# Will this change to a Trainium2 kernel pass its check?

The kernel runs 3 model parts in a row (mamba780, stable3, mt5d) on the 8 cores of one Trainium2 chip. It is written with Tile and Bass and kept as a source tree under src/, which a build step joins into one file. The check builds it, runs it in the instruction-level simulator with the race detector on, and compares the outputs with a reference. The source before the change passes.

## The change

~~~diff
--- a/src/common/exchange.py
+++ b/src/common/exchange.py
@@ -9,10 +9,8 @@
     def send(self, mine):
         cc = self.handle
         cc.remote_dma_broadcast_einops(self.every, mine, remote_sem=cc.sems[0], repeat="R p f -> S p R f")
-        trigger = cc.last_trigger
         cc.wait_inc(cc.sems[0], ARRIVALS, acquire=[self.every])
         self.block.__exit__(None, None, None)
-        return trigger
 def gather(k, every, mine):
-    return Gather(k, every).send(mine)
+    Gather(k, every).send(mine)
 
--- a/src/common/stream.py
+++ b/src/common/stream.py
@@ -4,8 +4,8 @@
     def __init__(self, k, lists):
         self.k, self.waiting = k, [load for loads in lists for load in loads]
         self.held = None
-    def hold(self, trigger):
-        self.held = trigger
+    def hold(self, arrived):
+        self.held = arrived
     def reach(self, stage):
         order, rows = self.k.arena.order, self.k.arena.rows
         later = []
@@ -14,7 +14,7 @@
                 piece = PIECE if name.startswith("s_") else None
                 load = self.k.nc.sync.dma_start(out=self.k[name][index], in_=source, max_dma_last_dim=piece)
                 if self.held is not None:
-                    follow(self.k, load, self.held, "bulk load after a send")
+                    follow(self.k, load, self.held, "bulk load after a gather")
                     self.held = None
             else:
                 later.append((name, index, source))
--- a/src/mamba780/outproj.py
+++ b/src/mamba780/outproj.py
@@ -7,11 +7,12 @@
     return exchange.Gather(k, k["m_all"][:].bitcast(F32))
 def project(k, gather):
     nc, every = k.nc, k["m_all"]
-    k.stream.hold(gather.send(k["m_pack"][:].bitcast(F32)))
+    gather.send(k["m_pack"][:].bitcast(F32))
     nc.scalar.preload_act_table_set("natural_log_exp_and_others")
     pe.warm(k, 1, k["m_pack"][:, :CH], WARM)
     total = k["m_rms"][:]
-    nc.vector.tensor_reduce(out=total, in_=every[:].bitcast(F32)[:, :, CH // 2], axis=AX.X, op=ALU.add)
+    arrived = nc.vector.tensor_reduce(out=total, in_=every[:].bitcast(F32)[:, :, CH // 2], axis=AX.X, op=ALU.add)
+    k.stream.hold(arrived)
     inverse_root(k, total, total, 1.0 / INNER, EPS)
     ps = k.bank(0, (P, OUT), F32, "m_ps_out")
     pe.chain(k, ps[:], [(every[:, r, c * T : (c + 1) * T], k["m_wo"][:, r * CC + c, :]) for r in range(8) for c in range(CC)])
@@ -21,7 +22,6 @@
     for n, (a, b) in enumerate(PARTS):
         nc.vector.bn_stats(out=stat[:, 6 * n : 6 * n + 6], in_=out[:, a:b])
 def hand_over(k, every):
-    send = exchange.gather(k, every[:].bitcast(F32), k["m_out"][:].bitcast(F32))
-    k.stream.hold(send)
-    k.nc.sync.dma_start(out=k.outs[0][:, :].rearrange("p (r n) -> p r n", r=8), in_=every[:, :, :OUT])
+    exchange.gather(k, every[:].bitcast(F32), k["m_out"][:].bitcast(F32))
+    k.nc.gpsimd.dma_start(out=k.outs[0][:, :].rearrange("p (r n) -> p r n", r=8), in_=every[:, :, :OUT])
 
--- a/src/mamba780/plan.py
+++ b/src/mamba780/plan.py
@@ -3,10 +3,10 @@
 ROWS = [
     ("m_x", (P, D), BF16, "boot", "mamba_norm"),
     ("m_xs", (P, OUT), BF16, "boot", "mamba_out"),
-    ("m_small", (1, 3 * HEADS), BF16, "boot", "mamba_norm"),
+    ("m_small", (1, 3 * HEADS), BF16, "boot", "mamba_in"),
     ("m_ga", (P, KC), BF16, "boot", "mamba_norm"),
-    ("m_go", (CC, P), BF16, "boot", "mamba_norm"),
-    ("m_taps", (TAPS, UC * P), BF16, "boot", "mamba_norm"),
+    ("m_go", (CC, P), BF16, "boot", "mamba_in"),
+    ("m_taps", (TAPS, UC * P), BF16, "boot", "mamba_in"),
     ("m_wdt", (P, KC, HEADS), BF16, "boot", "mamba_in"),
     ("m_wu", (P, KC, UC * P), BF16, "boot", "mamba_in"),
     ("m_wz", (P, KC, CH), BF16, "boot", "mamba_in"),
@@ -17,9 +17,9 @@
     ("m_ht", (P, KC, T), BF16, "mamba_norm", "mamba_in"),
     ("m_vec", (P, 3 * HEADS), F32, "mamba_norm", "mamba_decay"),
     ("m_gcol", (P, CC), F32, "mamba_norm", "mamba_mix"),
-    ("m_tcol", (P, UC, TAPS), BF16, "mamba_norm", "mamba_norm"),
+    ("m_tcol", (P, UC, TAPS), BF16, "mamba_norm", "mamba_in"),
     ("m_diag", (P, UC, TAPS, P), BF16, "mamba_norm", "mamba_conv"),
-    ("m_scol", (P, CC), F32, "mamba_norm", "mamba_norm"),
+    ("m_scol", (P, CC), F32, "mamba_norm", "mamba_in"),
     ("m_sdiag", (P, CC, P), BF16, "mamba_norm", "mamba_mix"),
     ("m_ut", (P, UC, T + 4), BF16, "boot", "mamba_conv"),
     ("m_gate", (P, CC, T), F32, "mamba_in", "mamba_mix"),
--- a/src/schedule.py
+++ b/src/schedule.py
@@ -18,10 +18,10 @@
     pe.warm(k, 7, k["ones"][:], 36)
     gather = mamba_out.open_gather(k)
     k.enter("mamba_norm")
-    mamba_norm.vectors(k)
     mamba_norm.norm(k)
     k.enter("mamba_in")
     dt = inproj.steps(k)
+    mamba_norm.vectors(k)
     k.enter("mamba_decay")
     decay.step_sizes(k, dt)
     decay.fades(k)
@@ -39,8 +39,8 @@
     mamba_out.hand_over(k, k["s_y0"])
 def stable(k):
     stable_norm.vectors(k)
+    stable_norm.norm(k)
     k.enter("stable_norm")
-    stable_norm.norm(k)
     stable_norm.plain_row(k)
     k.enter("stable_qkv")
     qkv.residual(k)
--- a/src/stable3/config.py
+++ b/src/stable3/config.py
@@ -12,7 +12,7 @@
 EPS = 1e-6
 GROUP = 8
 OCTETS = 16
-FOLD = (1, 2)
+RUN = 10
 HALF = 64
 VALUES = OCTETS * GROUP * E + 64
 SHARDS = {
--- a/src/stable3/norm.py
+++ b/src/stable3/norm.py
@@ -19,7 +19,7 @@
     nc, stat, mean = k.nc, k["s_stat"], k["s_mean"]
     sent = k["s_y0"][:].bitcast(F32)[:, :, OUT // 2 :].rearrange("p r (n s) -> p r n s", n=2)
     parts = stat[:, :16].rearrange("p (r n) s -> p r n s", n=2)
-    nc.vector.tensor_copy(parts, sent)
+    k.stream.hold(nc.vector.tensor_copy(parts, sent))
     nc.vector.tensor_copy(stat[:, 16:], stat[:, :11])
     nc.vector.bn_aggr(out=mean[:, :2], in_=stat[:])
     inverse_root(k, mean[:, 2:3], mean[:, 1:2], 1.0, EPS)
--- a/src/stable3/outproj.py
+++ b/src/stable3/outproj.py
@@ -12,5 +12,5 @@
     exchange.gather(k, k["s_every"][:], k["s_out"][:])
 def store(k):
     every = k["s_every"]
-    k.nc.sync.dma_start(out=k.outs[1][:, :], in_=every[:].rearrange("p r n -> p (r n)"))
+    k.nc.gpsimd.dma_start(out=k.outs[1][:, :], in_=every[:].rearrange("p r n -> p (r n)"))
 
--- a/src/stable3/plan.py
+++ b/src/stable3/plan.py
@@ -1,6 +1,6 @@
 from src.common.base import BF16, F32, P, at
 from src.mamba780.config import SLOT
-from src.stable3.config import B, CH, D, E, FOLD, GROUP, HALF, HEADS, KC, OCTETS, S, TILES, TURN, VALUES, WIDE
+from src.stable3.config import B, CH, D, E, GROUP, HALF, HEADS, KC, OCTETS, S, TILES, TURN, VALUES, WIDE
 ROWS = [
     ("s_y0", (P, 8, SLOT), BF16, "mamba_hand", "stable_norm"),
     ("s_x2", (P, D), BF16, "stable_norm", "stable_qkv"),
@@ -8,16 +8,16 @@
     ("s_turn", (1, 2 * TURN), BF16, "boot", "stable_norm"),
     ("s_wq", (P, KC, CH), BF16, "boot", "stable_pairs"),
     ("s_wk", (P, KC, CH), BF16, "mamba_hand", "stable_t0"),
-    ("s_wv", (P, KC, CH), BF16, "mamba_hand", "stable_t0"),
+    ("s_wv", (P, KC, CH), BF16, "stable_norm", "stable_t0"),
     *((f"s_k{t}{a}", (P, HALF, E), BF16, "stable_norm", f"stable_t{t}") for t in range(TILES) for a in range(2)),
     *((f"s_v{t}", (P, VALUES), BF16, "stable_norm" if t < 2 else "stable_t1", f"stable_t{t}") for t in range(TILES)),
     ("s_wo", (E, 32, CH), BF16, "stable_t1", "stable_out"),
     ("s_gb", (P, 2, KC), F32, "mamba_norm", "stable_norm"),
     ("s_cs", (P, 2, 2 * TURN), F32, "mamba_norm", "stable_t0"),
-    ("s_stat", (P, 27, 6), F32, "stable_norm", "stable_norm"),
-    ("s_mean", (P, 4), F32, "stable_norm", "stable_norm"),
-    ("s_xn", (P, WIDE), BF16, "stable_norm", "stable_norm"),
-    ("s_ht", (P, KC, B), BF16, "stable_norm", "stable_t0"),
+    ("s_stat", (P, 27, 6), F32, "mamba_hand", "stable_norm"),
+    ("s_mean", (P, 4), F32, "mamba_hand", "stable_norm"),
+    ("s_xn", (P, WIDE), BF16, "mamba_hand", "stable_norm"),
+    ("s_ht", (P, KC, B), BF16, "mamba_hand", "stable_t0"),
     ("s_qkv", (B, 3, CH), BF16, "stable_pairs", "stable_t0"),
     ("s_res", (B, CH), BF16, "stable_qkv", "stable_out"),
     ("s_rot", (P, 2, TILES, 2 * TURN), F32, "stable_pairs", "stable_t0"),
@@ -26,7 +26,7 @@
     ("s_vn", (P, TILES, E), F32, "stable_t0", "stable_t2"),
     ("s_new", (P, TILES), F32, "stable_t0", "stable_t2"),
     *((f"s_prod{a}", (P, HALF, E), BF16, "stable_pairs", "stable_t2") for a in range(2)),
-    *((f"s_flat{a}", (P, E // FOLD[a], HALF), BF16, "stable_t0", "stable_t2") for a in range(2)),
+    ("s_s", (P, TILES, S), F32, "stable_t0", "stable_t2"),
     ("s_soft", (P, TILES, 8), F32, "stable_t0", "stable_t2"),
     ("s_p", (P, TILES, S), BF16, "stable_t0", "stable_t2"),
     *((f"s_{n}{a}", (P, GROUP, P), BF16, "stable_t0", "stable_t2") for n in ("pm", "pt") for a in range(2)),
--- a/src/stable3/qkv.py
+++ b/src/stable3/qkv.py
@@ -5,11 +5,11 @@
     pid = k.pid("sync")
     k.nc.sync.dma_start(out=k["s_res"][:], in_=k["s_x2"][FIRST : FIRST + B, ds(pid * CH, CH)])
 def project(k, n):
-    ps = k.bank(n, (B, CH), F32, "s_ps_qkv")
+    ps = k.bank(n + 1, (B, CH), F32, "s_ps_qkv")
     pe.chain(k, ps[:], [(k["s_ht"][:, c, :], k["s_w" + "qkv"[n]][:, c, :]) for c in range(KC)])
     k.nc.scalar.copy(k["s_qkv"][:, n, :], ps[:])
 def pairs(k, first, count):
-    ps = k.bank(3, (P, TILES, 512), F32, "s_ps_pair")
+    ps = k.bank(4, (P, TILES, 512), F32, "s_ps_pair")
     row = ps[:, :, : count * E].rearrange("p t (n e) -> p t n e", e=E)
     for t in range(TILES):
         pe.chain(k, row[:, t], [(k["pick"][:, t, h, :], k["s_qkv"][:, first : first + count, h * E : (h + 1) * E]) for h in range(HEADS)])
--- a/src/stable3/scores.py
+++ b/src/stable3/scores.py
@@ -1,23 +1,24 @@
 from src.common import pe
 from src.common.base import ALU, AX, F32, FN, P, spread
-from src.stable3.config import E, FOLD, HALF, S, SCALE
+from src.stable3.config import E, HALF, RUN, SCALE
 def scores(k, t):
     nc = k.nc
-    ps = k.bank(6, (P, S), F32, "s_ps_s")
     q = spread(k["s_q"][:, t, :], 1, HALF)
     for a in range(2):
-        prod, flat = k[f"s_prod{a}"], k[f"s_flat{a}"]
+        prod = k[f"s_prod{a}"]
         nc.vector.tensor_tensor(out=prod[:], in0=k[f"s_k{t}{a}"][:], in1=q, op=ALU.mult)
-        n = E
-        for _ in range(FOLD[a] - 1):
-            n //= 2
-            nc.vector.tensor_tensor(out=prod[:, :, :n], in0=prod[:, :, :n], in1=prod[:, :, n : 2 * n], op=ALU.add)
-        nc.scalar.copy(flat[:].rearrange("p e s -> p s e"), prod[:, :, :n])
-        pe.chain(k, ps[:, a * HALF : (a + 1) * HALF], [(k["ident"][:], flat[:, e, :]) for e in range(n)], first=a == 0)
-    return ps
+        ps = k.bank(2 * a, (P, 2, 512), F32, "s_ps_s")
+        part = HALF // 2
+        for g in range(2):
+            rows = prod[:, g * part : (g + 1) * part]
+            out = ps[:, g, : part * RUN].rearrange("p (s e) -> p s e", e=RUN)
+            pe.chain(k, out, [(k["ident"][:], rows[:, :, e : e + RUN]) for e in range(0, E, RUN)])
+        sums = k["s_s"][:, t, a * HALF : (a + 1) * HALF].rearrange("p (g s) -> p g s", g=2)
+        nc.vector.tensor_reduce(out=sums, in_=ps[:, :, : part * RUN].rearrange("p g (s e) -> p g s e", e=RUN), axis=AX.X, op=ALU.add)
+    return k["s_s"][:, t, :]
 def softmax(k, t, s):
     nc, soft = k.nc, k["s_soft"][:, t]
-    s, new = s[:], k["s_new"][:, t : t + 1]
+    new = k["s_new"][:, t : t + 1]
     top, shift, total, fresh = (soft[:, n : n + 1] for n in range(4))
     nc.vector.tensor_reduce(out=top, in_=s, axis=AX.X, op=ALU.max)
     nc.vector.tensor_scalar(out=shift, in0=top, scalar1=new, scalar2=-SCALE, op0=ALU.max, op1=ALU.mult)
--- a/src/stable3/values.py
+++ b/src/stable3/values.py
@@ -10,7 +10,7 @@
     out = pm[:].rearrange("m i (g p) -> m i g p", g=GROUP)
     nc.vector.tensor_scalar(out=k["s_p"][:, t, :], in0=k["s_p"][:, t, :], scalar1=inverse, scalar2=None, op0=ALU.mult)
     nc.vector.tensor_tensor(out=out, in0=spread(p, 2, GROUP), in1=mask, op=ALU.mult)
-    ps = k.bank(t % 2, (P, GROUP, P), BF16, "s_ps_pt")
+    ps = k.bank(4 + t % 2, (P, GROUP, P), BF16, "s_ps_pt")
     for i in range(GROUP):
         pe.flip(k, ps[:, i, :], pm[:, i, :])
     nc.scalar.copy(k[f"s_pt{t % 2}"][:], ps[:])
~~~

## Review

The diff moves mamba_norm.vectors behind inproj.steps and stable_norm.norm ahead of its stage in src/schedule.py. In which order do the stages run, and what stands between each enter and the moved calls?

~~~text
$ cat -n src/schedule.py | sed -n '1,75p'
1	from src.common import pe
2	from src.common.base import F32, P
3	from src.mamba780 import conv, decay, inproj
4	from src.mamba780 import mix as mamba_mix
5	from src.mamba780 import norm as mamba_norm
6	from src.mamba780 import outproj as mamba_out
7	from src.mt5d import cross, ffn, memory, selfattn
8	from src.stable3 import norm as stable_norm
9	from src.stable3 import outproj as stable_out
10	from src.stable3 import qkv, scores, values
11	from src.stable3.config import B, HEADS, TILES
12	STAGES = [
13	    "boot", "mamba_norm", "mamba_in", "mamba_decay", "mamba_conv", "mamba_mix", "mamba_out", "mamba_hand",
14	    "stable_norm", "stable_qkv", "stable_pairs", "stable_t0", "stable_t1", "stable_t2", "stable_out",
15	    "mt5_self", "mt5_cross", "mt5_ffn", "end",
16	]
17	def mamba(k):
18	    pe.warm(k, 7, k["ones"][:], 36)
19	    gather = mamba_out.open_gather(k)
20	    k.enter("mamba_norm")
21	    mamba_norm.vectors(k)
22	    mamba_norm.norm(k)
23	    k.enter("mamba_in")
24	    dt = inproj.steps(k)
25	    k.enter("mamba_decay")
26	    decay.step_sizes(k, dt)
27	    decay.fades(k)
28	    inproj.channels(k)
29	    inproj.gate(k)
30	    k.enter("mamba_conv")
31	    conv.conv(k)
32	    k.enter("mamba_mix")
33	    mamba_mix.links(k)
34	    mamba_mix.values(k)
35	    mamba_mix.mix(k)
36	    k.enter("mamba_out")
37	    mamba_out.project(k, gather)
38	    k.enter("mamba_hand")
39	    mamba_out.hand_over(k, k["s_y0"])
40	def stable(k):
41	    stable_norm.vectors(k)
42	    k.enter("stable_norm")
43	    stable_norm.norm(k)
44	    stable_norm.plain_row(k)
45	    k.enter("stable_qkv")
46	    qkv.residual(k)
47	    k.enter("stable_pairs")
48	    qkv.query(k)
49	    mix = k.bank(7, (P, HEADS * B), F32, "s_ps_mix")
50	    for t in range(TILES):
51	        k.enter(f"stable_t{t}")
52	        values.clear_pads(k, t)
53	        s = scores.scores(k, t)
54	        if t == 0:
55	            qkv.key_and_value(k)
56	        scores.softmax(k, t, s)
57	        values.weights(k, t)
58	        values.mix(k, t, mix)
59	    values.finish(k, mix)
60	    k.enter("stable_out")
61	    stable_out.send(k)
62	    memory.transpose(k)
63	    stable_out.project(k)
64	    stable_out.hand_over(k)
65	    memory.keys(k)
66	    stable_out.store(k)
67	def mt5(k):
68	    k.enter("mt5_self")
69	    selfattn.run(k, memory.values)
70	    k.enter("mt5_cross")
71	    cross.run(k)
72	    k.enter("mt5_ffn")
73	    ffn.run(k)
~~~

The stage list shows dt from inproj.steps used by decay.step_sizes at line 26, so the moved mamba_norm.vectors would run between them. Which tiles and PSUM banks does mamba_norm.vectors in src/mamba780/norm.py, imported at line 5, use?

~~~text
$ cat -n src/mamba780/norm.py | sed -n '1,60p'
1	from src.common import pe
2	from src.common.base import ALU, BF16, F32, FN, P, spread
3	from src.common.norms import rms_scale
4	from src.mamba780.config import CC, CH, D, EPS, HEADS, KC, T, TAPS, UC
5	def vectors(k):
6	    nc = k.nc
7	    ps = k.bank(6, (P, 3 * HEADS), F32, "m_ps_vec")
8	    pe.chain(k, ps[:], [(k["ones"][:1, :], k["m_small"][:])])
9	    nc.vector.tensor_copy(k["m_vec"][:], ps[:])
10	    for half in range(2):
11	        rows = slice(64 * half, 64 * half + 64)
12	        nc.vector.tensor_copy(k["m_scol"][rows, :], k["m_vec"][rows, 2 * HEADS + half :: 2])
13	    col = k.bank(7, (P, 2, 512), BF16, "m_ps_col")
14	    for m in range(UC):
15	        pe.flip(k, col[:, 0, TAPS * m : TAPS * m + TAPS], k["m_taps"][:, m * P : (m + 1) * P])
16	    pe.flip(k, col[:, 1, :CC], k["m_go"][:])
17	    nc.vector.tensor_copy(k["m_tcol"][:], col[:, 0, : UC * TAPS].rearrange("p (m j) -> p m j", j=TAPS))
18	    nc.vector.tensor_copy(k["m_gcol"][:], col[:, 1, :CC])
19	    for m in range(UC):
20	        nc.gpsimd.tensor_tensor(out=k["m_diag"][:, m], in0=spread(k["ident"][:], 1, TAPS), in1=spread(k["m_tcol"][:, m], 2, P), op=ALU.mult)
21	    nc.gpsimd.tensor_tensor(out=k["m_sdiag"][:], in0=spread(k["ident"][:], 1, CC), in1=spread(k["m_scol"][:], 2, P), op=ALU.mult)
22	    nc.gpsimd.memset(k["m_ut"][:, :, :3], 0.0)
23	def norm(k):
24	    nc = k.nc
25	    rms_scale(k, k["m_scale"][:], k["m_x"][:], k["m_junk"][:], EPS)
26	    nc.vector.tensor_scalar(out=k["m_xn"][:], in0=k["m_x"][:], scalar1=k["m_scale"][:], scalar2=None, op0=ALU.mult)
27	    xn = k["m_xn"][:].rearrange("t (p c) -> t c p", c=KC)
28	    for half in range(2):
29	        ps = k.bank(4 + half, (P, KC // 2, T), BF16, "m_ps_ht")
30	        a = half * KC // 2
31	        for c in range(KC // 2):
32	            pe.flip(k, ps[:, c, :], xn[:, a + c, :])
33	        g = k["m_ga"][:, a : a + KC // 2]
34	        nc.vector.tensor_tensor(out=k["m_ht"][:, a : a + KC // 2, :], in0=ps[:], in1=spread(g, 2, T), op=ALU.mult)
~~~

mamba_norm.vectors takes bank 6 for m_ps_vec at line 7 and bank 7 for m_ps_col at line 13, and norm takes banks 4 and 5. Which bank does inproj.steps, imported in src/schedule.py line 3, give dt, and which tiles does it and the rest of that file read?

~~~text
$ cat -n src/mamba780/inproj.py | sed -n '1,60p'
1	from src.common import pe
2	from src.common.base import F32, FN, P
3	from src.mamba780.config import CC, HEADS, KC, T, UC
4	def steps(k):
5	    ps = k.bank(6, (P, HEADS), F32, "m_ps_dt")
6	    pe.chain(k, ps[:], [(k["m_ht"][:, c, :], k["m_wdt"][:, c, :]) for c in range(KC)])
7	    return ps
8	def project(k, ps, weight, chunks):
9	    for c in range(KC):
10	        for m in range(chunks):
11	            opens = c == 0 and m % 4 == 0
12	            k.nc.tensor.matmul(ps[:, m, :], weight[:, c, m * P : (m + 1) * P], k["m_ht"][:, c, :], start=opens, stop=c == KC - 1, skip_group_check=True)
13	def channels(k):
14	    ps = k.bank(0, (P, UC, T), F32, "m_ps_u")
15	    project(k, ps, k["m_wu"], UC)
16	    k.nc.scalar.copy(k["m_ut"][:, :2, 3 : 3 + T], ps[:, :2, :])
17	    k.nc.vector.tensor_copy(k["m_ut"][:, 2:, 3 : 3 + T], ps[:, 2:, :])
18	def gate(k):
19	    ps = k.bank(2, (P, CC, T), F32, "m_ps_z")
20	    project(k, ps, k["m_wz"], CC)
21	    k.nc.scalar.activation(out=k["m_gate"][:], in_=ps[:], func=FN.Silu)
~~~

The lines of mamba_norm show k.bank calls with a number, a shape and a name. Which bank number and shape does each k.bank call in the source take?

~~~text
$ grep -rnE '\.bank\(|def bank|def enter|def pid' src
src/stable3/norm.py:8:    g = k.bank(6, (P, 2 * KC), BF16, "s_ps_g")
src/stable3/norm.py:11:    ps = k.bank(6, (P, 2 * TURN), F32, "s_ps_turn")
src/stable3/norm.py:34:        ps = k.bank(bank, (P, b - a, P), BF16, "s_ps_ht")
src/stable3/values.py:13:    ps = k.bank(t % 2, (P, GROUP, P), BF16, "s_ps_pt")
src/stable3/outproj.py:8:    ps = k.bank(0, (B, CH), F32, "s_ps_out")
src/stable3/scores.py:6:    ps = k.bank(6, (P, S), F32, "s_ps_s")
src/stable3/qkv.py:8:    ps = k.bank(n, (B, CH), F32, "s_ps_qkv")
src/stable3/qkv.py:12:    ps = k.bank(3, (P, TILES, 512), F32, "s_ps_pair")
src/mamba780/mix.py:5:    ps = k.bank(7, (P, T), F32, "m_ps_link")
src/mamba780/mix.py:9:    ps = k.bank(3, (P, CC, P), BF16, "m_ps_val")
src/mamba780/mix.py:17:    ps = k.bank(6, (P, CC, T), F32, "m_ps_mix")
src/mamba780/mix.py:25:    ss = k.bank(7, (P, 1), F32, "m_ps_ss")
src/mamba780/norm.py:7:    ps = k.bank(6, (P, 3 * HEADS), F32, "m_ps_vec")
src/mamba780/norm.py:13:    col = k.bank(7, (P, 2, 512), BF16, "m_ps_col")
src/mamba780/norm.py:29:        ps = k.bank(4 + half, (P, KC // 2, T), BF16, "m_ps_ht")
src/mamba780/inproj.py:5:    ps = k.bank(6, (P, HEADS), F32, "m_ps_dt")
src/mamba780/inproj.py:14:    ps = k.bank(0, (P, UC, T), F32, "m_ps_u")
src/mamba780/inproj.py:19:    ps = k.bank(2, (P, CC, T), F32, "m_ps_z")
src/mamba780/decay.py:16:    run = k.bank(6, (P, HEADS), F32, "m_ps_run")
src/mamba780/decay.py:19:    ps = k.bank(4, (P, HEADS, T), F32, "m_ps_fade")
src/mamba780/conv.py:5:    ps = k.bank(0, (P, UC, T), F32, "m_ps_conv")
src/mamba780/outproj.py:16:    ps = k.bank(0, (P, OUT), F32, "m_ps_out")
src/schedule.py:49:    mix = k.bank(7, (P, HEADS * B), F32, "s_ps_mix")
src/common/arena.py:46:    def bank(self, first, shape, dtype, name):
src/common/pe.py:7:    ps = k.bank(bank, (P, view.shape[-1]), F32, "warm")
src/common/kernel.py:5:    def enter(self, stage):
src/common/kernel.py:9:    def bank(self, *args):
src/common/kernel.py:10:        return self.arena.bank(*args)
src/common/kernel.py:13:    def pid(self, engine):
src/mt5d/selfattn.py:14:    v = k.bank(2, (T, CH), F32, "t_ps_v")
src/mt5d/selfattn.py:17:    s = k.bank(3, (T, HEADS, T), F32, "t_ps_s")
src/mt5d/selfattn.py:21:    pt = k.bank(4, (T, HEADS, T), BF16, "t_ps_pt")
src/mt5d/selfattn.py:22:    mix = k.bank(5, (P, 2, T), F32, "t_ps_mix")
src/mt5d/norm.py:10:    ps = k.bank(7, (P, KC, T), BF16, "t_ps_ht")
src/mt5d/cross.py:11:    mix = k.bank(5, (P, 2, T), F32, "t_ps_cmix")
src/mt5d/cross.py:13:        s = k.bank(2 * (h % 2), (T, 2, 512), F32, "t_ps_cs")
src/mt5d/cross.py:18:        pt = k.bank(4, (P, MC, T), BF16, "t_ps_cpt")
src/mt5d/memory.py:8:        ps = k.bank(2, (P, KC, P), BF16, "t_ps_mem")
src/mt5d/memory.py:17:            ps = k.bank(6, (E, M // 2), F32, "t_ps_ck")
src/mt5d/memory.py:23:        ps = k.bank(2, (P, CH), F32, "t_ps_cv")
(44 lines in all)
~~~

Both m_ps_dt (inproj.py line 5) and m_ps_vec (mamba780/norm.py line 7) take bank 6, and the changed order writes vec after dt. The grep also showed def bank at line 46 of src/common/arena.py. What happens there to a tile that already holds a bank, and where is memory of SBUF tiles set?

~~~text
$ cat -n src/common/arena.py | sed -n '1,75p'
1	from src.common.base import P, WORD
2	SBUF_BYTES = 212_800
3	ALIGN = 64
4	BANK = 2048
5	BANKS = 8
6	def width(shape, dtype):
7	    n = WORD[dtype]
8	    for s in shape[1:]:
9	        n *= s
10	    return n
11	class Arena:
12	    def __init__(self, tc, stages, rows):
13	        self.tc, self.order = tc, {s: i for i, s in enumerate(stages)}
14	        self.rows = {r[0]: r for r in rows}
15	        assert len(self.rows) == len(rows), "a tile name is used twice"
16	        self.offset = self._place(rows)
17	        self.tiles, self.counts = {}, {}
18	    def _life(self, row):
19	        a, b = self.order[row[3]], self.order[row[4]]
20	        assert a <= b, row
21	        return a, b
22	    def _place(self, rows):
23	        offset, placed = {}, []
24	        for row in sorted(rows, key=lambda r: (-width(r[1], r[2]), self._life(r)[0])):
25	            size = -(-width(row[1], row[2]) // ALIGN) * ALIGN
26	            a, b = self._life(row)
27	            taken = sorted((o, o + s) for o, s, c, d in placed if a <= d and c <= b)
28	            at = 0
29	            for lo, hi in taken:
30	                if at + size <= lo:
31	                    break
32	                at = max(at, hi)
33	            assert at + size <= SBUF_BYTES, f"no room for {row[0]}: {at + size} bytes"
34	            offset[row[0]] = at
35	            placed.append((at, size, a, b))
36	        self.used = max(o + s for o, s, _, _ in placed)
37	        return offset
38	    def open(self, stack):
39	        self.sbuf = stack.enter_context(self.tc.sbuf_pool(name="arena", bufs=1))
40	        self.psum = stack.enter_context(self.tc.psum_pool(name="banks", bufs=1))
41	    def __getitem__(self, name):
42	        if name not in self.tiles:
43	            _, shape, dtype, _, _ = self.rows[name]
44	            self.tiles[name] = self.sbuf.tile(list(shape), dtype, name=name, offset=self.offset[name])
45	        return self.tiles[name]
46	    def bank(self, first, shape, dtype, name):
47	        n = self.counts[name] = self.counts.get(name, 0) + 1
48	        assert first * BANK + width(shape, dtype) <= BANKS * BANK and shape[0] <= P
49	        return self.psum.tile(list(shape), dtype, name=f"{name}_{n}", offset=first * BANK)
~~~

The k.bank list confirms that decay.py also takes bank 6 for m_ps_run at line 16, and schedule.py line 26 passes dt to decay.step_sizes. Does step_sizes in decay.py read dt from PSUM, after m_ps_vec would hold bank 6, and does it read m_vec?

~~~text
$ cat -n src/mamba780/decay.py | sed -n '1,40p'
1	from src.common import pe
2	from src.common.base import ALU, F32, FN, P
3	from src.mamba780.config import HEADS, T
4	def step_sizes(k, ps):
5	    nc, s = k.nc, k["m_step"]
6	    z, a, dt = s[:, 0], s[:, 1], s[:, 2]
7	    nc.vector.tensor_tensor(out=z, in0=ps[:], in1=k["m_vec"][:, :HEADS], op=ALU.add)
8	    nc.scalar.activation(out=a, in_=z, func=FN.Abs)
9	    nc.scalar.activation(out=a, in_=a, func=FN.Exp, scale=-1.0)
10	    nc.scalar.activation(out=a, in_=a, func=FN.Ln, bias=1.0)
11	    nc.vector.scalar_tensor_tensor(out=dt, in0=z, scalar=0.0, in1=a, op0=ALU.max, op1=ALU.add)
12	    nc.scalar.activation(out=s[:, 3], in_=k["m_vec"][:, HEADS : 2 * HEADS], func=FN.Exp)
13	    nc.vector.scalar_tensor_tensor(out=k["m_dta"][:], in0=dt, scalar=-1.0, in1=s[:, 3], op0=ALU.mult, op1=ALU.mult)
14	def fades(k):
15	    nc = k.nc
16	    run = k.bank(6, (P, HEADS), F32, "m_ps_run")
17	    pe.chain(k, run[:], [(k["upto"][:], k["m_dta"][:])])
18	    nc.vector.tensor_scalar(out=k["m_nrun"][:], in0=run[:], scalar1=-1.0, scalar2=None, op0=ALU.mult)
19	    ps = k.bank(4, (P, HEADS, T), F32, "m_ps_fade")
20	    for h in range(HEADS):
21	        row = k["m_dta"][:, h : h + 1].broadcast_to([P, P])
22	        pe.chain(k, ps[:, h, :], [(row, k["upto"][:]), (k["ident"][:], k["future"][:])])
23	    for h in range(HEADS):
24	        nc.scalar.activation(out=k["m_fade"][:, h, :], in_=ps[:, h, :], func=FN.Exp, bias=k["m_nrun"][:, h : h + 1])
25	    nc.scalar.preload_act_table(FN.Silu)
~~~

step_sizes at decay.py line 7 reads dt from PSUM together with m_vec, while arena.py line 49 puts m_ps_dt and m_ps_vec at the same offset, 6*BANK. What does the library's pool do with a tile placed at an explicit offset over a live one: wait, release it, or refuse?

~~~text
$ grep -rnE 'overlap|evict|released|release\(|deadlock|Deadlock' lib/concourse
(library or docs, not printed)
~~~

The library grep pointed to lib/concourse/tile_scheduler.py lines 119 to 149 for a deadlock exception on parked instructions, but not to the rule for overlapping offsets. What do the docs say of a tile at an explicit offset, its release, and a read of a tile already replaced?

~~~text
$ grep -rnE 'offset=|releas|stale|deadlock|same (bytes|slot|offset)' docs
(library or docs, not printed)
~~~

The docs grep pointed to lines 46 to 66 of docs/trainium-docs/programming-models/02-tile.md: hand-placed tiles may overlap and a first write waits for tiles written earlier. On whose uses exactly does m_ps_vec's first write wait, and what becomes of the later read of m_ps_dt?

~~~text
$ cat -n docs/trainium-docs/programming-models/02-tile.md | sed -n '44,66p'
(library or docs, not printed)
~~~

The page says a hand-placed tile's first write waits for the last use of tiles written earlier on its bytes. That makes m_ps_vec wait for step_sizes, unless the scheduler may place vec before dt. Does the source set a manual order or priority?

~~~text
$ grep -rnE 'TileContext|manual_schedule|priority|add_manual_dep|declare_no_dep|reuse_waits|def follow|def chain|def flip|def warm|tc\.block' src
src/common/order.py:2:def follow(k, later, earlier, reason):
src/common/order.py:4:    k.tc.add_manual_dep(later.ins, earlier.ins.name, info, reason=reason)
src/common/pe.py:2:def chain(k, out, pairs, first=True, last=True):
src/common/pe.py:6:def warm(k, bank, view, n):
src/common/pe.py:10:def flip(k, out, in_):
~~~

The rule for tiles at offsets leaves open whether written earlier means program order or the order the scheduler chooses. What do the Tile pages say of reordering instructions and of the order in which tile slots are granted?

~~~text
$ grep -rnE 'program order|reorder|priorit|Deadlock|in the order (you|they|the)' docs/trainium-docs/programming-models/02-tile.md
(library or docs, not printed)
~~~

Line 110 of 02-tile.md says the default scheduler picks ready instructions by priority rather than keeping traced order, and src/ sets no manual schedule. Does lib/concourse say whether tiles that overlap by offset take their bytes in traced order or in scheduled order?

~~~text
$ grep -rnE 'trace(d)? (first|earlier|before|order)|written earlier|(its|same|those|their|tile'"'"'s) bytes.*(tile|slot|wait)|tile.*first write|slot_waits|hand-placed|placed tile' lib/concourse
(library or docs, not printed)
~~~

The last grep did not show whether bytes at overlapping offsets are granted in traced or scheduled order. That point stays open. The heaviest hazard is bank 6: m_ps_vec is now written behind m_ps_dt, whose reader needs m_vec. Does the check end in that cycle of waits?

## Verdict

1. The change moves mamba_norm.vectors behind inproj.steps (schedule.py lines 21 and 24).
2. inproj.py line 5 places m_ps_dt in bank 6. mamba780/norm.py line 7 places m_ps_vec in bank 6 too. arena.py line 49 turns both into offset 6*BANK of one pool, so they share bytes.
3. Before, vectors was traced first: m_ps_vec had its last use at norm.py line 9, and m_ps_dt then took the bank.
4. Now m_ps_dt is traced first and its reader is decay.py line 7, which also reads m_vec. norm.py line 9 writes m_vec from m_ps_vec.
5. The Tile page says that the first write of a tile at an offset waits for the last use of tiles written earlier on its bytes. So the matmul at norm.py line 8 waits for decay.py line 7, which waits for norm.py line 9, which waits for that matmul: a cycle.
6. Open: the default scheduler may reorder ready instructions. If bytes are granted in scheduled order, m_ps_vec could go first and the cycle would vanish. Traced order is likely, and weighs more.
7. Bank 7 of m_ps_col carries no such cycle in norm.py lines 13 to 18. The new banks of scores, qkv and values, the SBUF lifetimes, the hold on bulk loads and the gpsimd stores were not worked through and stay open.

Forecast: deadlock.

## The check

~~~text
tile_stack_mamba780_stable3_mt5d.py: 34 modules, 998 lines
E   concourse.bass_interp.DeadlockException: Deadlock detected!
E   Tile m_ps_vec_1_246 (needed by I-247, InstMatmult from src/common/pe.py:5) is waiting for a slot of tag 'offset=12288 bytes=2048 bufs=1 align_bytes=32' of pool 'banks' (bufs=1); all of that tag's slots are held by m_ps_dt_1_233.
E   Tile t_mix_1347 (needed by I-1348, InstMemset from src/mt5d/memory.py:6) is waiting for a slot of tag 'offset=119296 bytes=384 bufs=1 align_bytes=32' of pool 'arena' (bufs=1); live tiles on the bytes of that tag's free slots: s_k11_602.
E   Tile t_wq_1131 (needed by I-1132, InstDMACopy from src/common/stream.py:15) is waiting for a slot of tag 'offset=106752 bytes=2304 bufs=1 align_bytes=32' of pool 'arena' (bufs=1); live tiles on the bytes of that tag's free slots: s_k10_600.
E   Tile t_wk_1133 (needed by I-1134, InstDMACopy from src/common/stream.py:15) is waiting for a slot of tag 'offset=109056 bytes=2304 bufs=1 align_bytes=32' of pool 'arena' (bufs=1); live tiles on the bytes of that tag's free slots: s_k10_600, s_k11_602.
E   Tile t_wv_1135 (needed by I-1136, InstDMACopy from src/common/stream.py:15) is waiting for a slot of tag 'offset=111360 bytes=2304 bufs=1 align_bytes=32' of pool 'arena' (bufs=1); live tiles on the bytes of that tag's free slots: s_k11_602.
E   Tile t_wcq_1137 (needed by I-1138, InstDMACopy from src/common/stream.py:15) is waiting for a slot of tag 'offset=113664 bytes=2304 bufs=1 align_bytes=32' of pool 'arena' (bufs=1); live tiles on the bytes of that tag's free slots: s_k11_602.
E   Tile t_wg_1334 (needed by I-1335, InstDMACopy from src/common/stream.py:15) is waiting for a slot of tag 'offset=100608 bytes=3072 bufs=1 align_bytes=32' of pool 'arena' (bufs=1); live tiles on the bytes of that tag's free slots: s_k10_600.
E   Tile t_wu_1336 (needed by I-1337, InstDMACopy from src/common/stream.py:15) is waiting for a slot of tag 'offset=103680 bytes=3072 bufs=1 align_bytes=32' of pool 'arena' (bufs=1); live tiles on the bytes of that tag's free slots: s_k10_600.
E   If the tiles on a line above must be live at the same time, raise bufs= for their tag or give some of them another tag.
E   If tiles on the same bytes must be live at the same time, give one of them other bytes, for example with offset= or a larger ring window.
Core 0 deadlocked waiting for tile slot m_ps_vec_1_246 (space=PSUM, bytes=262144, tag=Some("offset=12288 bytes=2048 bufs=1 align_bytes=32_banks_98")) in I-247
Core 0 deadlocked waiting for tile slot t_mix_1347 (space=SB, bytes=49152, tag=Some("offset=119296 bytes=384 bufs=1 align_bytes=32_arena_95")) in I-1348
Core 0 deadlocked waiting for tile slot t_wq_1131 (space=SB, bytes=294912, tag=Some("offset=106752 bytes=2304 bufs=1 align_bytes=32_arena_95")) in I-1132
Core 0 deadlocked waiting for tile slot t_wk_1133 (space=SB, bytes=294912, tag=Some("offset=109056 bytes=2304 bufs=1 align_bytes=32_arena_95")) in I-1134
Core 0 deadlocked waiting for tile slot t_wv_1135 (space=SB, bytes=294912, tag=Some("offset=111360 bytes=2304 bufs=1 align_bytes=32_arena_95")) in I-1136
Core 0 deadlocked waiting for tile slot t_wcq_1137 (space=SB, bytes=294912, tag=Some("offset=113664 bytes=2304 bufs=1 align_bytes=32_arena_95")) in I-1138
Core 0 deadlocked waiting for tile slot t_wg_1334 (space=SB, bytes=393216, tag=Some("offset=100608 bytes=3072 bufs=1 align_bytes=32_arena_95")) in I-1335
Core 0 deadlocked waiting for tile slot t_wu_1336 (space=SB, bytes=393216, tag=Some("offset=103680 bytes=3072 bufs=1 align_bytes=32_arena_95")) in I-1337
(cores stuck: [0]; every core's waits and its program are in check.log)
1 failed
~~~

## Finding the cause

The run shows the build stopped: m_ps_vec_1_246 waits for the bank 6 slot held by m_ps_dt_1_233, so here m_ps_dt had the bank first. Another bank for m_ps_vec may be a cure. How large are CC, UC, HEADS and T, which size the tiles on banks 0, 2 and 4?

~~~text
$ cat -n src/mamba780/config.py | sed -n '1,40p'
1	from src.common.base import ALL
2	T, D, INNER, STATE = 128, 1536, 3072, 128
3	KC = D // 128
4	HEADS, E = 6, 64
5	CH = HEADS * E
6	CC = CH // 128
7	UC = CC + 2
8	TAPS = 4
9	OUT = D // 8
10	EPS = 1e-5
11	PARTS = ((0, 64), (64, 192))
12	SLOT = OUT + 24
13	PACK = CH + 2
14	SHARDS = {
15	    "mamba780_w_z": (None, ALL),
16	    "mamba780_w_dt": (None, ALL),
17	    "mamba780_dt_bias": (ALL,),
18	    "mamba780_a_log": (ALL,),
19	    "mamba780_skip": (ALL,),
20	    "mamba780_g_o": (ALL,),
21	    "mamba780_w_o": (None, ALL),
22	}
~~~

The earlier k.bank list puts s_ps_ht in src/stable3/norm.py at a variable bank, and the diff moves stable_norm.norm before enter. Which banks and tiles does that file use?

~~~text
$ cat -n src/stable3/norm.py | sed -n '1,50p'
1	from src.common import pe
2	from src.common.base import ALU, BF16, F32, FN, P
3	from src.common.norms import inverse_root
4	from src.mamba780.config import OUT
5	from src.stable3.config import B, D, EPS, FIRST, KC, TURN, WC, WIDE
6	def vectors(k):
7	    nc = k.nc
8	    g = k.bank(6, (P, 2 * KC), BF16, "s_ps_g")
9	    pe.flip(k, g[:], k["s_g"][:])
10	    nc.vector.tensor_copy(k["s_gb"][:].rearrange("p a c -> p (a c)"), g[:])
11	    ps = k.bank(6, (P, 2 * TURN), F32, "s_ps_turn")
12	    pe.chain(k, ps[:], [(k["ones"][:1, :], k["s_turn"][:])])
13	    cs = k["s_cs"]
14	    for half in range(2):
15	        out = slice(half * TURN, (half + 1) * TURN)
16	        nc.vector.tensor_copy(cs[:, 0, out], ps[:, :TURN])
17	        nc.vector.tensor_scalar(out=cs[:, 1, out], in0=ps[:, TURN:], scalar1=2.0 * half - 1.0, scalar2=None, op0=ALU.mult)
18	def statistics(k):
19	    nc, stat, mean = k.nc, k["s_stat"], k["s_mean"]
20	    sent = k["s_y0"][:].bitcast(F32)[:, :, OUT // 2 :].rearrange("p r (n s) -> p r n s", n=2)
21	    parts = stat[:, :16].rearrange("p (r n) s -> p r n s", n=2)
22	    k.stream.hold(nc.vector.tensor_copy(parts, sent))
23	    nc.vector.tensor_copy(stat[:, 16:], stat[:, :11])
24	    nc.vector.bn_aggr(out=mean[:, :2], in_=stat[:])
25	    inverse_root(k, mean[:, 2:3], mean[:, 1:2], 1.0, EPS)
26	def norm(k):
27	    nc, y0 = k.nc, k["s_y0"][:, :, :OUT]
28	    statistics(k)
29	    mean = k["s_mean"]
30	    xn = k["s_xn"][:].rearrange("p (r n) -> p r n", n=OUT)
31	    for a, b in ((0, 4), (4, 8)):
32	        nc.vector.tensor_scalar(out=xn[:, a:b], in0=y0[:, a:b], scalar1=mean[:, :1], scalar2=mean[:, 2:3], op0=ALU.subtract, op1=ALU.mult)
33	    for bank, a, b in ((3, 0, 6), (4, 6, 12)):
34	        ps = k.bank(bank, (P, b - a, P), BF16, "s_ps_ht")
35	        for c in range(a, b):
36	            pe.flip(k, ps[:, c - a, :], k["s_xn"][:, c * P : (c + 1) * P])
37	        for c in [*range(a, b), *range(WC + a, min(WC + b, KC))]:
38	            gain, bias = k["s_gb"][:, 0, c : c + 1], k["s_gb"][:, 1, c : c + 1]
39	            out, in_ = k["s_ht"][:, c, :], ps[:, c % WC - a, FIRST : FIRST + B]
40	            if bank == 4:
41	                nc.scalar.activation(out=out, in_=in_, func=FN.Identity, scale=gain, bias=bias)
42	            else:
43	                nc.vector.tensor_scalar(out=out, in0=in_, scalar1=gain, scalar2=bias, op0=ALU.mult, op1=ALU.add)
44	def plain_row(k):
45	    nc, x = k.nc, k["s_x2"]
46	    nc.gpsimd.tensor_copy(x[:, :WIDE].rearrange("p (r n) -> p r n", n=OUT), k["s_y0"][:, :, :OUT])
47	    nc.gpsimd.tensor_copy(x[:, WIDE:], x[:, : D - WIDE])
~~~

Six of the seven t_ lines of the message name loads from src/common/stream.py line 15, and the line of t_mix names a memset from src/mt5d/memory.py line 6; their slots lie on bytes of s_k10 or s_k11. How does reach in that file trace loads, and at which stage do they start?

~~~text
$ cat -n src/common/stream.py | sed -n '1,30p'
1	from src.common.order import follow
2	PIECE = 1280
3	class Stream:
4	    def __init__(self, k, lists):
5	        self.k, self.waiting = k, [load for loads in lists for load in loads]
6	        self.held = None
7	    def hold(self, arrived):
8	        self.held = arrived
9	    def reach(self, stage):
10	        order, rows = self.k.arena.order, self.k.arena.rows
11	        later = []
12	        for name, index, source in self.waiting:
13	            if order[rows[name][3]] <= order[stage]:
14	                piece = PIECE if name.startswith("s_") else None
15	                load = self.k.nc.sync.dma_start(out=self.k[name][index], in_=source, max_dma_last_dim=piece)
16	                if self.held is not None:
17	                    follow(self.k, load, self.held, "bulk load after a gather")
18	                    self.held = None
19	            else:
20	                later.append((name, index, source))
21	        self.waiting = later
~~~

The message names m_ps_dt as the holder of the slot of m_ps_vec, and s_k10_600 and s_k11_602 as live tiles on the bytes of the t_ slots. Does check.log give more on what holds s_k10 and s_k11?

~~~text
$ grep -rnE 'm_ps_vec|m_ps_dt|s_k10_600|s_k11_602' check.log
20169:Core 0 deadlocked waiting for tile slot m_ps_vec_1_246 (space=PSUM, bytes=262144, tag=Some("offset=12288 bytes=2048 bufs=1 align_bytes=32_banks_98")) in instruction I-247
20307:E   Tile m_ps_vec_1_246 (needed by I-247, InstMatmult from src/common/pe.py:5) is waiting for a slot of tag 'offset=12288 bytes=2048 bufs=1 align_bytes=32' of pool 'banks' (bufs=1); all of that tag's slots are held by m_ps_dt_1_233.
20308:E   Tile t_mix_1347 (needed by I-1348, InstMemset from src/mt5d/memory.py:6) is waiting for a slot of tag 'offset=119296 bytes=384 bufs=1 align_bytes=32' of pool 'arena' (bufs=1); live tiles on the bytes of that tag's free slots: s_k11_602.
20309:E   Tile t_wq_1131 (needed by I-1132, InstDMACopy from src/common/stream.py:15) is waiting for a slot of tag 'offset=106752 bytes=2304 bufs=1 align_bytes=32' of pool 'arena' (bufs=1); live tiles on the bytes of that tag's free slots: s_k10_600.
20310:E   Tile t_wk_1133 (needed by I-1134, InstDMACopy from src/common/stream.py:15) is waiting for a slot of tag 'offset=109056 bytes=2304 bufs=1 align_bytes=32' of pool 'arena' (bufs=1); live tiles on the bytes of that tag's free slots: s_k10_600, s_k11_602.
20311:E   Tile t_wv_1135 (needed by I-1136, InstDMACopy from src/common/stream.py:15) is waiting for a slot of tag 'offset=111360 bytes=2304 bufs=1 align_bytes=32' of pool 'arena' (bufs=1); live tiles on the bytes of that tag's free slots: s_k11_602.
20312:E   Tile t_wcq_1137 (needed by I-1138, InstDMACopy from src/common/stream.py:15) is waiting for a slot of tag 'offset=113664 bytes=2304 bufs=1 align_bytes=32' of pool 'arena' (bufs=1); live tiles on the bytes of that tag's free slots: s_k11_602.
20313:E   Tile t_wg_1334 (needed by I-1335, InstDMACopy from src/common/stream.py:15) is waiting for a slot of tag 'offset=100608 bytes=3072 bufs=1 align_bytes=32' of pool 'arena' (bufs=1); live tiles on the bytes of that tag's free slots: s_k10_600.
20314:E   Tile t_wu_1336 (needed by I-1337, InstDMACopy from src/common/stream.py:15) is waiting for a slot of tag 'offset=103680 bytes=3072 bufs=1 align_bytes=32' of pool 'arena' (bufs=1); live tiles on the bytes of that tag's free slots: s_k10_600.
~~~

check.log names I-247 as stuck on the bank 6 slot, and config.py gives CC 3 and UC 5. Bank 3 seems open before m_ps_val. Which calls of pe.warm, whose bank is an argument, could lie on bank 3 in the mamba stages?

~~~text
$ grep -rnE 'warm\(' src
src/mamba780/outproj.py:12:    pe.warm(k, 1, k["m_pack"][:, :CH], WARM)
src/schedule.py:18:    pe.warm(k, 7, k["ones"][:], 36)
src/common/pe.py:6:def warm(k, bank, view, n):
~~~

The grep shows pe.warm called with bank 1 at outproj.py line 12 and bank 7 at schedule.py line 18, so neither names bank 3. Up to mix.py line 9 the list gives u on 0, ht and fade from 4, z on 2. Does the build get past I-247 with m_ps_vec on bank 3?

The message names I-247, the matmul of m_ps_vec at pe.py line 5, waiting for the slot at offset 12288 (6*2048), held by m_ps_dt. inproj.steps opens m_ps_dt in bank 6 at line 5 and returns it at line 7; its reader is decay.py line 7, which also reads m_vec. m_vec is written by norm.py line 9 from m_ps_vec, which norm.py line 7 puts in bank 6. So the matmul waits for the release of m_ps_dt, the release waits for step_sizes, and step_sizes waits for the matmul. The hunk in src/schedule.py that traces mamba_norm.vectors after inproj.steps set it off; before, m_ps_vec had its last use ahead of m_ps_dt.

~~~diff
--- a/src/mamba780/norm.py
+++ b/src/mamba780/norm.py
@@ -4,7 +4,7 @@
 from src.mamba780.config import CC, CH, D, EPS, HEADS, KC, T, TAPS, UC
 def vectors(k):
     nc = k.nc
-    ps = k.bank(6, (P, 3 * HEADS), F32, "m_ps_vec")
+    ps = k.bank(3, (P, 3 * HEADS), F32, "m_ps_vec")
     pe.chain(k, ps[:], [(k["ones"][:1, :], k["m_small"][:])])
     nc.vector.tensor_copy(k["m_vec"][:], ps[:])
     for half in range(2):
~~~

The build should get past I-247, since m_ps_vec no longer shares bytes with m_ps_dt, and the waits of the t_ tiles likely vanish with it. The outputs likely match and the check likely passes; hazards of the other hunks that were not worked through remain possible.

~~~text
tile_stack_mamba780_stable3_mt5d.py: 34 modules, 998 lines
Relative error of output 0 in the simulator: 3.954e-03
Relative error of output 1 in the simulator: 5.103e-03
Relative error of output 2 in the simulator: 7.989e-03
1 passed
~~~

## Why

The change traces mamba_norm.vectors after inproj.steps in src/schedule.py. Line 5 of src/mamba780/inproj.py puts m_ps_dt in bank 6, and line 7 of src/mamba780/norm.py put m_ps_vec there too. The reader of m_ps_dt, line 7 of decay.py, also reads m_vec, which line 9 of norm.py copies from m_ps_vec. So the matmul into m_ps_vec waited for the slot held by m_ps_dt, while the read of m_ps_dt needed that matmul's result. The first run stopped at the build and named both tiles. With m_ps_vec alone moved to bank 3, the second run passed.

In these runs, m_ps_vec and m_ps_dt in one bank held with vectors traced before steps and failed with vectors traced between steps and step_sizes, whereas that later place held once m_ps_vec had bank 3.

Read before the verdict: src/schedule.py:1-75, src/mamba780/norm.py:1-60, src/mamba780/inproj.py:1-60, src/common/arena.py:1-75, src/mamba780/decay.py:1-40, docs/trainium-docs/programming-models/02-tile.md:44-66.
